# Will this change to a Trainium2 kernel pass its check?

The kernel runs 3 model parts in a row (sana, mpt1b, qwenmoe) on the 8 cores of one Trainium2 chip. It is written with Tile and Bass and kept as a source tree under src/, which a build step joins into one file. The check builds it, runs it in the instruction-level simulator with the race detector on, and compares the outputs with a reference. The source before the change passes.

## The change

~~~diff
--- a/src/common/arena.py
+++ b/src/common/arena.py
@@ -27,7 +27,7 @@
         for other, a, b, f, l in self.placed:
             assert hi <= a or b <= lo or last < f or l < first, f"{name} and {other} share bytes"
         self.placed.append((name, lo, hi, first, last))
-        self.made.append((self.nc.alloc_sbuf_tensor_at(name, list(shape), dtype, offset=self.base + lo), last))
+        self.made.append((self.nc.alloc_sbuf_tensor_at(name, list(shape), dtype, offset=self.base + lo), first, last))
         return self.made[-1][0]
 class Shelf:
     def __init__(self, arena, region, offset=0):
--- a/src/common/banks.py
+++ b/src/common/banks.py
@@ -4,6 +4,7 @@
     def __init__(self, nc, es, i):
         self.t = es.enter_context(nc.psum_tensor(f"bank{i}", [128, 512], F32))
         self.free = ()
+        self.used = False
     @property
     def f32(self):
         return self.t[:]
@@ -17,5 +18,6 @@
         bank = self.banks[self.i % len(self.banks)]
         self.i += 1
         wait(pe, *bank.free)
+        bank.used = True
         return bank
 
--- a/src/common/consts.py
+++ b/src/common/consts.py
@@ -7,7 +7,7 @@
     def __init__(self, e, shelf):
         nc, pool, dve = e.nc, e.pool, e.dve
         self.identf = shelf.put("identf", [P, P], F32, 0, 6)
-        self.ident = shelf.put("ident", [P, P], BF, 0, 6)
+        self.ident = shelf.put("ident", [P, P], BF, 0, 7)
         self.ones = shelf.put("ones", [P, P], BF, 0, 6)
         self.blocks = shelf.put("blocks", [P, P], F32, 0, 1)
         self.eps = shelf.put("eps", [P, 2], F32, 0, 6)
--- a/src/common/env.py
+++ b/src/common/env.py
@@ -15,6 +15,9 @@
         self.wide = Ring(banks[4:8])
         self.stream = Stream(tc)
         self.exchange = Exchange(tc)
-    def tensors(self, phase):
-        return [t[:] for t, last in self.arena.made if last >= phase] + [b.t[:] for b in self.banks]
+    def begin(self):
+        for bank in self.banks:
+            bank.used = False
+    def tensors(self, first, last):
+        return [t[:] for t, a, b in self.arena.made if a <= last and b >= first] + [b.t[:] for b in self.banks if b.used]
 
--- a/src/mpt1b/order.py
+++ b/src/mpt1b/order.py
@@ -4,7 +4,6 @@
     e, c, m = k.e, k.c, k.m
     Gm = prepare.make_G(e, m, k.more, "mpt1b_g_m", [m.G_read])
     down = lambda *pieces: [prepare.load_down(e, m, k.ins, i, [*k.free_sana, e.pe.at()]) for i in pieces]
-    keys = lambda *pieces: [qprep.load_keys(e, k.q, k.ins, i, [e.pe.at()]) for i in pieces]
     down(0, 1)
     QK, T, S, X, here, M, C, x2 = {}, {}, {}, {}, {}, {}, {}, {}
     def scored(t):
@@ -16,11 +15,11 @@
     for t in range(3):
         M[t] = columns.merged(e, c, m, t, x[t])
         QK[t] = qkv.queries_keys(e, c, m, t, x[t], k.gw_qkv, M[t], [lambda: scored(t - 1)] if t else [])
-        down(2 * t + 2) if t < 2 else keys(0)
+        down(2 * t + 2)
         qkv.values(e, m, t, M[t], [lambda: mixed(t - 1)] if t else [])
-        down(2 * t + 3) if t < 2 else keys(1)
+        down(2 * t + 3) if t < 2 else None
     scored(2)
-    down(6, 7)
+    down(7)
     gw = prepare.fold(e, m, "up", [Gm])
     def residual(t, *calls):
         y = attend.residual(e, m, t, k.p.y0[:, t + 1, 0:256], here[t], calls)
@@ -29,21 +28,22 @@
     residual(0)
     mixed(2)
     residual(1, lambda: send(0))
-    keys(2)
     residual(2, lambda: send(1))
-    keys(3)
     send(2)
     return x2, gw
 def first_tile(k, x2, gw):
     e, c, m, q = k.e, k.c, k.m, k.q
-    qprep.load_query(e, q, k.ins, [e.pe.at()])
+    for i in range(4):
+        qprep.load_keys(e, q, k.ins, i, [e.pe.at()])
+    qprep.load_query(e, q, k.ins, [])
     k.M = [columns.merged(e, c, m, 3, x2[0])]
-    k.H = {0: mlp.hidden(e, c, m, 0, x2[0], gw, k.M[0])}
+    H = mlp.hidden(e, c, m, 0, x2[0], gw, k.M[0])
     k.y0.send(k.p.y0_all, k.p.y0[:], [k.y0_made, x2[2]])
     qprep.load_weights(e, q, k.ins, [e.pe.at()])
     e.nc.scalar.preload_act_table_set(k.ROOTS)
     k.M += [columns.merged(e, c, m, 3 + t, x2[t]) for t in (1, 2)]
-    k.part = mlp.parts(e, m, 0, mlp.turned(e, c, m, 0, k.H[0]))
+    k.part = mlp.parts(e, m, 0, mlp.turned(e, c, m, 0, H))
+    k.H = [mlp.hidden(e, c, m, 1, x2[1], gw, k.M[1])]
     k.y0.finish()
 def last(k, t, here):
     y = mlp.summed(k.e, k.c, k.m, t, here)
--- a/src/mpt1b/plan.py
+++ b/src/mpt1b/plan.py
@@ -6,40 +6,39 @@
         a, self.mine = e.arena, mine
         self.w_qkv = a.place("mw_qkv", "M", 0, [P, KT, 3 * COLS], BF, 0, 3)
         self.w_o = a.place("mw_o", "M", 24576, [P, KT, COLS], BF, 0, 3)
-        self.w_up = a.place("mw_up", "D", 0, [P, KT, HIDDEN], BF, 1, 5)
+        self.w_up = a.place("mw_up", "D", 20736, [P, KT, HIDDEN], BF, 1, 5)
         self.w_down = a.place("mw_down", "E", 0, [P, HT, D], BF, 3, 6)
         self.xT = [a.place(f"mxT{t}", "XT", 4608 * (5 + t), [P, KT, P], BF, 3, 3) for t in range(TILES)]
-        self.x2T = [a.place(f"mx2T{t}", "XT", 4608 * (5 + t), [P, KT, P], BF, 4, 5 if t else 4) for t in range(TILES)]
+        self.x2T = [a.place(f"mx2T{t}", "XT", 4608 * (5 + t), [P, KT, P], BF, 4, 4 + t // 2) for t in range(TILES)]
         self.mixT = [a.place(f"mmixT{t}", "XT", 4608 * (1 + t), [P, KT, P], BF, 3, 3) for t in range(TILES)]
-        self.got = [a.place(f"mgot{t}", "XT", 4608 * (1 + t), [P, 8, COLS], BF, 4, 6 if t else 5) for t in range(TILES)]
-        self.y1_all = [a.place(f"y1_all{t}", "XT", 4608 * i, [P, 8, COLS], BF, 6 if t else 5, 6) for t, i in enumerate((5, 1, 7))]
+        self.got = [a.place(f"mgot{t}", "XT", 4608 * (1 + t), [P, 8, COLS], BF, 4, 5 + t) for t in range(TILES)]
+        self.y1_all = [a.place(f"y1_all{t}", "XT", 4608 * i, [P, 8, COLS], BF, 5 + t, 6 + t // 2) for t, i in enumerate((5, 1, 7))]
         self.part = [a.place(f"mpart{i}", "XT", 4608 * 4 * i, [P, D], BF, 4, 6) for i in range(2)]
-        s = Shelf(a, "D", 40960)
+        s, end = Shelf(a, "D", 8192), Shelf(a, "D", 53504)
         self.qkN = [s.put(f"mqkN{i}", [P, 2 * COLS], BF, 3, 3) for i in range(2)]
         self.vN = s.put("mvN", [P, TILES, COLS], BF, 3, 3)
         self.qkT = s.put("mqkT", [P, 4, T], BF, 3, 3)
         self.s = [s.put(f"ms{h}", [P, T], F32, 3, 3) for h in range(2)]
         self.p = [s.put(f"mp{h}", [P, T], BF, 3, 3) for h in range(2)]
-        self.pT = [s.put(f"mpT{h}", [P, T], BF, 3, 3) for h in range(2)]
-        self.bias = s.put("mbias", [P, 2, T], F32, 1, 3)
-        s = Shelf(a, "D", 40960)
+        self.bias = end.put("mbias", [P, 2, T], F32, 1, 3)
+        self.pT = [x.put(f"mpT{h}", [P, T], BF, 3, 3) for h, x in enumerate((s, end))]
+        self.gap, self.hide = (a.place(f"m{n}", "D", 8192 + at, [P, w], F32, 1, 1) for n, at, w in (("gap", 0, T), ("hide", 1536, P)))
+        s = Shelf(a, "D", 8192)
         self.hid = [s.put(f"mhid{i}", [P, HIDDEN], BF, 4, 6) for i in range(2)]
         self.hidT = [s.put(f"mhidT{i}", [P, HT, P], BF, 4, 6) for i in range(2)]
-        self.gap = a.place("mgap", "D", 40960, [P, T], F32, 1, 1)
-        self.hide = a.place("mhide", "D", 40960 + 1536, [P, P], F32, 1, 1)
         s = small
-        self.x2 = s.put("mx2", [P, TILES, COLS], F32, 3, 6)
-        self.y1 = s.put("my1", [P, TILES, COLS], BF, 5, 6)
+        self.x2 = s.put("mx2", [P, TILES, COLS], F32, 3, 7)
+        self.y1 = s.put("my1", [P, TILES, COLS], BF, 5, 7)
         self.xc = [s.put(f"mxc{i}", [P, COLS], BF, 2, 3) for i in range(2)]
         self.own = s.put("mown", [P, 2, COLS], BF, 0, 3)
         self.slope_bf = s.put("mslope_bf", [P, 2], BF, 0, 2)
         self.slope = s.put("mslope", [P, 4], F32, 0, 2)
         self.stat = [s.put(f"mstat{i}", [P, 8], F32, 2, 3) for i in range(2 * TILES)]
         self.stats = [s.put(f"mstats{i}", [P, 8, 8], F32, 2, 4) for i in range(2 * TILES)]
-        self.tmp = [s.put(f"mtmp{i}", [P, 8], F32, 2, 5 if i > TILES else 4) for i in range(2 * TILES)]
+        self.tmp = [s.put(f"mtmp{i}", [P, 8], F32, 2, 4 + i // 5) for i in range(2 * TILES)]
         self.red = [s.put(f"mred{h}", [P, 8], F32, 3, 3) for h in range(2)]
-        self.md = [s.put(f"mmd{i}", [P, P], BF, 0, 5 if i else 4) for i in range(TILES)]
-        self.rows = [s.put(f"mrows{i}", [P, P], BF, 2, 5 if i > TILES else 4) for i in range(2 * TILES)]
+        self.md = [s.put(f"mmd{i}", [P, P], BF, 0, 4 + i // 2) for i in range(TILES)]
+        self.rows = [s.put(f"mrows{i}", [P, P], BF, 2, 4 + i // 5) for i in range(2 * TILES)]
         self.G = s.put("mG", [P, 17, 32], BF, 0, 3)
         s = Shelf(a, "W", 24576)
         self.gw_qkv = s.put("mgw_qkv", [P, 3 * COLS], BF, 3, 3)
--- a/src/mpt1b/prepare.py
+++ b/src/mpt1b/prepare.py
@@ -12,9 +12,9 @@
     for i, n in enumerate("qkv"):
         e.stream.put(f"m_{n}", [rows_of(m.w_qkv[:, :, COLS * i:COLS * i + COLS], I[f"mpt1b_w_{n}"])])
     e.stream.put("m_o", [rows_of(m.w_o[:], I["mpt1b_w_o"])])
-def load_up(e, m, I, k, after):
-    m.up_loads.append(f"m_up{k}")
-    e.stream.put(m.up_loads[-1], [(m.w_up[:, i, :], I["mpt1b_w_up"][P * i:P * i + P, :]) for i in (2 * k, 2 * k + 1)], after)
+def load_up(e, m, I, first, last, after):
+    m.up_loads.append(f"m_up{first}")
+    e.stream.put(m.up_loads[-1], [(m.w_up[:, i, :], I["mpt1b_w_up"][P * i:P * i + P, :]) for i in range(first, last)], after)
 def load_down(e, m, I, k, after):
     m.down_loads.append(f"m_down{k}")
     e.stream.put(m.down_loads[-1], [(m.w_down[:, k, :], I["mpt1b_w_down"][P * k:P * k + P, :])], after)
--- a/src/qwenmoe/plan.py
+++ b/src/qwenmoe/plan.py
@@ -8,18 +8,19 @@
         self.w_q = a.place("qw_q", "W", 16384, [P, KT, COLS], BF, 4, 6)
         self.w_kv = a.place("qw_kv", "M", 0, [P, KT, 2, COLS], BF, 4, 6)
         self.vals = a.place("qvals", "M", 16384, [P, PAIRS, 2, P], BF, 5, 6)
-        self.w_o = a.place("qw_o", "D", 32768, [P, KT, COLS], BF, 1, 6)
+        self.w_o = a.place("qw_o", "D", 0, [P, KT, COLS], BF, 1, 6)
         s = Shelf(a, "W", 28160)
         self.b3 = s.put("qb3", [B, 3 * COLS], BF, 3, 6)
         self.cs = s.put("qcs", [B, 2, 64], BF, 3, 6)
-        s = Shelf(a, "D", 49152)
+        s = Shelf(a, "D", 16384)
         self.qkv = s.put("qqkv", [B, 3 * COLS], F32, 4, 6)
-        self.rot = s.put("qrot", [B, 4, 2, 64], F32, 4, 6)
-        self.sin = s.put("qsin", [B, 4, 2, 64], F32, 4, 6)
         self.mine = s.put("qmine", [P, 2, B], BF, 4, 6)
         self.xT = s.put("qxT", [P, KT, B], BF, 4, 6)
         self.mixT = s.put("qmixT", [P, KT, B], BF, 4, 6)
-        s = Shelf(a, "D")
+        s = Shelf(a, "D", 53504)
+        self.rot = s.put("qrot", [B, 4, 2, 64], F32, 4, 6)
+        self.sin = s.put("qsin", [B, 4, 2, 64], F32, 4, 6)
+        s = Shelf(a, "D", 20736)
         self.xg = s.put("qxg", [P, KT, B], BF, 6, 6)
         self.sq = s.put("qsq", [P, KT, B], BF, 6, 6)
         self.sc = s.put("qsc", [B, 2, S + 1], F32, 6, 6)
--- a/src/sana/loads.py
+++ b/src/sana/loads.py
@@ -12,20 +12,18 @@
 def matrix(dst, w, cols):
     rest = w[2048:2240, cols].rearrange("(p j) n -> j p n", j=2)
     return [(dst[:, 0:16, :], w[0:2048, cols].rearrange("(k p) n -> p k n", p=P)), *((dst[0:96, 16 + j, :], rest[j]) for j in range(2))]
-def split(dst, w, cuts):
-    return [x for cols, at, n in cuts.parts for x in matrix(dst[:, :, at:at + n], w, cols)]
-def mix_order(dst, w, cuts):
-    main, rest = [], []
-    for cols, at, n in cuts.parts:
-        d, v = dst[:, :, at:at + n], w[:, cols]
-        f = v[0:7 * HEADS, :].rearrange("(r f) n -> r f n", f=HEADS)
-        pairs = d[:, 0:14, :].rearrange("p (r j) n -> p r j n", j=2)
-        main += [(pairs[:, :, j, :], f[:, P * j:P * j + P, :].rearrange("r p n -> p r n")) for j in range(2)]
-        main += [(d[64:112, 14, :], v[2016:2064, :]), (d[112:128, 14, :], v[2064:2080, :]), (d[:, 15, :], v[2080:2208, :])]
-        for r in range(8):
-            first = HEADS * r + 256 if r < 7 else 2208
-            rest.append((d[16 * r:16 * r + 16, 16:18, :], v[first:first + 32, :].rearrange("(j p) n -> p j n", p=16)))
-    return main, rest
+def part(dst, w, cuts, i):
+    cols, at, n = cuts.parts[i]
+    return matrix(dst[:, :, at:at + n], w, cols)
+def mix_order(dst, w, cuts, i):
+    cols, at, n = cuts.parts[i]
+    d, v = dst[:, :, at:at + n], w[:, cols]
+    f = v[0:7 * HEADS, :].rearrange("(r f) n -> r f n", f=HEADS)
+    pairs = d[:, 0:14, :].rearrange("p (r j) n -> p r j n", j=2)
+    main = [(pairs[:, :, j, :], f[:, P * j:P * j + P, :].rearrange("r p n -> p r n")) for j in range(2)]
+    main += [(d[64:112, 14, :], v[2016:2064, :]), (d[112:128, 14, :], v[2064:2080, :]), (d[:, 15, :], v[2080:2208, :])]
+    first = [HEADS * r + 256 for r in range(7)] + [2208]
+    return main, [(d[16 * r:16 * r + 16, 16:18, :], v[x:x + 32, :].rearrange("(j p) n -> p j n", p=16)) for r, x in enumerate(first)]
 def row(dst, v, cuts):
     return [(dst[:, at:at + n], v[cols].unsqueeze(0).to_broadcast((dst.shape[0], n))) for cols, at, n in cuts.parts]
 def columns(dst, x, cuts):
--- a/src/sana/mlp.py
+++ b/src/sana/mlp.py
@@ -40,7 +40,7 @@
     return e.exchange.send(f"x2{t}", [stats, *spread(p, slot, p.xt[4 + t])], slot, [m, (e.dve, centred)])
 def fold_up(e, p, ready):
     nc = e.nc
-    e.stream.wait(nc.tensor, "s_mup")
+    e.stream.wait(nc.tensor, "s_mup", "s_mup_rest")
     wait(nc.tensor, *ready)
     bank = e.side.take(nc.tensor)
     out = bank.f32[:, 0:COLS]
@@ -73,7 +73,7 @@
     return e.exchange.send(f"hid{t}", spread(p, slot, p.xt[t]), slot, [m])
 def output(e, c, p, t, arrived, meanwhile=()):
     nc, v, src = e.nc, e.nc.vector, p.xt[t]
-    e.stream.wait(nc.tensor, "s_mdown")
+    e.stream.wait(nc.tensor, "s_mdown", "s_mdown_rest")
     wait(nc.tensor, arrived, p.one[t])
     bank = e.acc.take(nc.tensor)
     out = bank.f32[:, 0:COLS]
--- a/src/sana/order.py
+++ b/src/sana/order.py
@@ -15,7 +15,9 @@
     k.more.turn(e, c)
     G = prepare.make_G(e, p, k.more)
     ready(2), head("k", 2), head("v", 0), head("v", 1, lambda: ready(3))
+    mprep.load_up(e, m, k.ins, 0, 8, [(e.dve, N[3])])
     head("v", 2), head("k", 3), head("v", 3)
+    mprep.load_up(e, m, k.ins, 8, 16, [A["k", 3]])
     here = {}
     divided = lambda t: N.__setitem__(t, state.divided(e, p, t, [A["q", t], ksum]))
     turned = lambda t: qT.__setitem__(t, state.queries(e, c, p, t, N[t]))
@@ -37,19 +39,16 @@
     return here, lambda: mixed(3)
 def tail(k, here, mixed):
     e, c, p, m = k.e, k.c, k.p, k.m
-    up = lambda i: mprep.load_up(e, m, k.ins, i, [e.pe.at()])
     e.stream.wait(e.nc.vector, "s_xo", "m_own")
     C, x2, M, H, hid, x = {}, {}, {}, {}, {}, {}
     send = lambda t: x2.__setitem__(t, mlp.send_residual(e, c, p, t, C[t]))
     for t in range(4):
         C[t] = mlp.residual(e, c, p, t, here[t], [lambda: send(t - 1)] if t else [mixed])
-        up(t)
     k.alibi = mprep.alibi(e, m, k.phase0)
     M = {t: mlp.merged(e, c, p, t, x2[t]) for t in range(2)}
     sent = lambda t: hid.__setitem__(t, mlp.send_hidden(e, c, p, t, H[t]))
     for t in range(4):
         H[t] = mlp.hidden(e, c, p, t, x2[t], k.gw, M[t], [lambda: sent(t - 1)] if t else [lambda: send(3)])
-        up(4 + t)
         if t == 1:
             e.nc.scalar.preload_act_table_set(k.ROOTS)
             M |= {t: mlp.merged(e, c, p, t, x2[t]) for t in (2, 3)}
--- a/src/sana/plan.py
+++ b/src/sana/plan.py
@@ -4,9 +4,9 @@
 class Plan:
     def __init__(self, e, small):
         a = e.arena
-        self.w = {m: a.place(f"sw_{m}", "D", 10368 * i, [P, KT, HEADS], BF, 0, 0) for i, m in enumerate("kvq")}
-        self.x = a.place("sx", "D", 31104, [P, TILES, D], BF, 0, 0)
-        self.xn = [a.place(f"sxn{i}", "D", 49024 + 4480 * i, [P, D], BF, 0, 0) for i in range(2)]
+        self.w = {m: a.place(f"sw_{m}", "D", at, [P, KT, HEADS], BF, 0, 0) for m, at in (("q", 0), ("v", 10368), ("k", 47616))}
+        self.x = a.place("sx", "D", 20736, [P, TILES, D], BF, 0, 0)
+        self.xn = [a.place(f"sxn{i}", "D", 38656 + 4480 * i, [P, D], BF, 0, 0) for i in range(2)]
         self.w |= {m: a.place(f"sw_{m}", "W", 10080 * i, [P, KT, COLS], BF, 0, 2) for i, m in enumerate(("o", "mup", "mdown"))}
         self.xt = [a.place(f"xt{i}", "XT", 4608 * i, [P, KT, P], BF, 0, 2) for i in range(8)]
         s = Shelf(a, "E")
--- a/src/sana/prepare.py
+++ b/src/sana/prepare.py
@@ -1,6 +1,6 @@
 from src.common.consts import ALU
 from src.common.ticks import wait
-from src.sana.loads import Slices, columns, matrix, mix_order, row, split
+from src.sana.loads import Slices, columns, matrix, mix_order, part, row
 def first_loads(e, p, I, gains):
     nc, put = e.nc, e.stream.put
     cuts = e.cuts = Slices(nc, nc.sync)
@@ -11,18 +11,19 @@
     tile(0), gains.load(e, p.gain_rows, p.gain_ends, "sp"), tile(1), mat("k"), tile(2), mat("v"), tile(3), mat("q")
 def late_loads(e, p, I):
     zero = e.dve.mark(e.nc.vector.memset(p.w["o"][0:64, 14, :], 0.0))
-    main, _ = mix_order(p.w["o"], I["sana_w_o"], e.cuts)
-    e.stream.put("s_o", main, [(e.dve, zero)])
+    p.zero = e.dve, zero
+    e.stream.put("s_o", mix_order(p.w["o"], I["sana_w_o"], e.cuts, 0)[0], [p.zero])
     for m in ("mup", "mdown"):
-        bias = [(p.w[m][96:97, 16, at:at + n], I[f"sana_b_{m}"][cols].unsqueeze(0)) for cols, at, n in e.cuts.parts] if m == "mdown" else []
-        e.stream.put(f"s_{m}", split(p.w[m], I[f"sana_w_{m}"], e.cuts) + bias)
-def small_loads(e, p, I):
-    here = Slices(e.nc, e.nc.gpsimd)
-    put = lambda name, pairs: e.stream.put(name, pairs, queue="pool")
+        e.stream.put(f"s_{m}", part(p.w[m], I[f"sana_w_{m}"], e.cuts, 0))
+def small_loads(e, p, I, here):
+    put = lambda name, pairs, after=(): e.stream.put(name, pairs, after, queue="pool")
     put("s_b_out", [x for i, m in enumerate(("o", "mup")) for x in row(p.b_out[:, i, :], I[f"sana_b_{m}"], here)])
     put("s_xo", columns(p.xo, I["sana_x"], here) + row(p.gm[:], I["sana_g_m"], here))
-    put("s_o_rest", mix_order(p.w["o"], I["sana_w_o"], here)[1])
-    return here
+    (_, wide), (main, narrow) = (mix_order(p.w["o"], I["sana_w_o"], here, i) for i in range(2))
+    put("s_o_rest", main + wide + narrow, [p.zero])
+    put("s_mup_rest", part(p.w["mup"], I["sana_w_mup"], here, 1))
+    bias = [(p.w["mdown"][96:97, 16, at:at + n], I["sana_b_mdown"][cols].unsqueeze(0)) for cols, at, n in here.parts]
+    put("s_mdown_rest", part(p.w["mdown"], I["sana_w_mdown"], here, 1) + bias)
 def make_G(e, p, gains):
     g, pool = e.nc.gpsimd, e.pool
     g.memset(p.own[:], 1.0)
--- a/src/schedule.py
+++ b/src/schedule.py
@@ -9,6 +9,7 @@
 from src.qwenmoe import attend as qattend, order as qwenmoe, prepare as qprep, tokens
 from src.qwenmoe.plan import Plan as QwenPlan
 from src.sana import order as sana, prepare
+from src.sana.loads import Slices
 from src.sana.plan import Plan as SanaPlan
 FIRST = ("sana_g_a", "sana_b_a")
 MORE = ("sana_g_m", "sana_b_m", "mpt1b_g_a", "mpt1b_g_m", "qwenmoe_g_a")
@@ -29,7 +30,9 @@
         prepare.first_loads(e, p, ins, self.gains)
         self.more.load(e, p.more_rows, p.more_ends, "pool")
         prepare.late_loads(e, p, ins)
-        mprep.small_loads(e, self.m, ins, prepare.small_loads(e, p, ins))
+        here = Slices(e.nc, e.nc.gpsimd)
+        mprep.small_loads(e, self.m, ins, here)
+        prepare.small_loads(e, p, ins, here)
         mprep.load_attention(e, self.m, ins)
         prepare.clear(e, p)
         mprep.start(e, self.m)
@@ -39,24 +42,23 @@
     def second(self):
         e, c, m, q = self.e, self.c, self.m, self.q
         qprep.load_values(e, q, self.ins, [])
-        H = [mmlp.hidden(e, c, m, 1, self.x2[1], self.gw, self.M[1])]
         self.keys = [qprep.turn_keys(e, c, q, i) for i in range(8)][6:]
         x = tokens.handed_over(e, c, q, m.y1, mpt1b.last(self, 0, self.part))
-        H.append(mmlp.hidden(e, c, m, 2, self.x2[2], self.gw, self.M[2]))
+        self.H.append(mmlp.hidden(e, c, m, 2, self.x2[2], self.gw, self.M[2]))
         self.read = [e.pe.at()]
         e.nc.scalar.preload_act_table_set(self.ROOTS)
-        s = qwenmoe.Steps(self, x)
+        s, h = qwenmoe.Steps(self, x), mmlp.turned(e, c, m, 1, self.H[0])
         s.project()
-        h = mmlp.turned(e, c, m, 1, H[0])
-        here = [mmlp.parts(e, m, 1, h, [[], [s.query], [s.score], [s.soften]])]
-        h = mmlp.turned(e, c, m, 2, H[1])
-        here.append(mmlp.parts(e, m, 2, h, [[], [s.weigh], [s.mix], []]))
-        mpt1b.last(self, 1, here[0])
-        y = qattend.output(e, c, q, s.here)
-        self.y2.send(q.y2_all[:], q.y2[:], [y])
-        mpt1b.last(self, 2, here[1])
+        here = mmlp.parts(e, m, 1, h, [[], [s.query], [s.score], [s.soften]])
+        h = mmlp.turned(e, c, m, 2, self.H[1])
+        self.part = mmlp.parts(e, m, 2, h, [[], [s.weigh], [s.mix], []])
+        mpt1b.last(self, 1, here)
+        self.y2.send(q.y2_all[:], q.y2[:], [qattend.output(e, c, q, s.here)])
         self.y1.finish()
         self.y2.finish()
+    def third(self):
+        mpt1b.last(self, 2, self.part)
+        self.y1.finish()
         self.e.exchange.finish()
     def end(self, sem):
         nc = self.e.nc
@@ -76,11 +78,18 @@
                 part = k.p.y0_all[:, r - 1] if r else k.p.y0[:]
                 nc.sync.dma_start(out=y0[:, :, 256 * r:256 * r + 256], in_=part[:, :, 0:256])
                 nc.sync.dma_start(out=y0[:, :, 2048 + 24 * r:2072 + 24 * r], in_=part[:, :, 256:280])
-        done, end = {}, tc.alloc_semaphore("end")
+        y1 = lambda t: nc.sync.dma_start(out=outs[1][128 * t:128 * t + 128, :].rearrange("p (r n) -> p r n", r=8), in_=k.m.y1_all[t][:])
+        done, end = {}, tc.alloc_semaphore("end2")
         with tc.tile_critical(name="second", done=done):
+            k.e.begin()
             k.second()
-            done[end, k.end(end)] = k.e.tensors(5)
-        for t in range(3):
-            nc.sync.dma_start(out=outs[1][128 * t:128 * t + 128, :].rearrange("p (r n) -> p r n", r=8), in_=k.m.y1_all[t][:])
+            done[end, k.end(end)] = k.e.tensors(5, 6)
+        y1(0), y1(1)
         nc.sync.dma_start(out=outs[2][:, :].rearrange("p (r n) -> p r n", r=8), in_=k.q.y2_all[:])
+        done, end = {}, tc.alloc_semaphore("end3")
+        with tc.tile_critical(name="third", done=done):
+            k.e.begin()
+            k.third()
+            done[end, k.end(end)] = k.e.tensors(7, 7)
+        y1(2)
 
~~~

## Review

The diff splits one critical section in src/schedule.py into "second" and "third" and moves the call of last for MPT-1B's tile 2 into "third". What is set up in lines 1-80 of src/schedule.py, and what does end signal?

~~~text
$ cat -n src/schedule.py | sed -n '1,80p'
1	from contextlib import ExitStack
2	from src.common.arena import Shelf
3	from src.common.consts import Consts
4	from src.common.env import Env
5	from src.common.gains import Gains
6	from src.common.outputs import Home, Spread
7	from src.mpt1b import mlp as mmlp, order as mpt1b, prepare as mprep
8	from src.mpt1b.plan import Plan as MptPlan
9	from src.qwenmoe import attend as qattend, order as qwenmoe, prepare as qprep, tokens
10	from src.qwenmoe.plan import Plan as QwenPlan
11	from src.sana import order as sana, prepare
12	from src.sana.plan import Plan as SanaPlan
13	FIRST = ("sana_g_a", "sana_b_a")
14	MORE = ("sana_g_m", "sana_b_m", "mpt1b_g_a", "mpt1b_g_m", "qwenmoe_g_a")
15	class Stack:
16	    ROOTS = "natural_log_exp_and_others"
17	    def __init__(self, tc, es, ins):
18	        self.ins, self.e = ins, Env(tc, es)
19	        self.shelf = Shelf(self.e.arena, "S")
20	        self.y0, self.y1, self.y2 = Home(self.e, "y0"), Spread(self.e, "y1"), Spread(self.e, "y2")
21	    def start(self):
22	        e, ins = self.e, self.ins
23	        e.nc.scalar.preload_act_table_set(self.ROOTS)
24	        self.c = Consts(e, self.shelf)
25	        self.gains, self.more = (Gains(e, self.shelf, n, [(v, ins[v]) for v in vs], l) for n, vs, l in (("gains", FIRST, 0), ("more_gains", MORE, 6)))
26	        p = self.p = SanaPlan(e, self.shelf)
27	        self.m, self.q = MptPlan(e, self.shelf, p.mine), QwenPlan(e)
28	        self.q.ident16 = self.c.ident[0:16, 0:16]
29	        prepare.first_loads(e, p, ins, self.gains)
30	        self.more.load(e, p.more_rows, p.more_ends, "pool")
31	        prepare.late_loads(e, p, ins)
32	        mprep.small_loads(e, self.m, ins, prepare.small_loads(e, p, ins))
33	        mprep.load_attention(e, self.m, ins)
34	        prepare.clear(e, p)
35	        mprep.start(e, self.m)
36	    def first(self):
37	        self.x2, self.gw = mpt1b.attention(self, sana.tail(self, *sana.attention(self)))
38	        mpt1b.first_tile(self, self.x2, self.gw)
39	    def second(self):
40	        e, c, m, q = self.e, self.c, self.m, self.q
41	        qprep.load_values(e, q, self.ins, [])
42	        H = [mmlp.hidden(e, c, m, 1, self.x2[1], self.gw, self.M[1])]
43	        self.keys = [qprep.turn_keys(e, c, q, i) for i in range(8)][6:]
44	        x = tokens.handed_over(e, c, q, m.y1, mpt1b.last(self, 0, self.part))
45	        H.append(mmlp.hidden(e, c, m, 2, self.x2[2], self.gw, self.M[2]))
46	        self.read = [e.pe.at()]
47	        e.nc.scalar.preload_act_table_set(self.ROOTS)
48	        s = qwenmoe.Steps(self, x)
49	        s.project()
50	        h = mmlp.turned(e, c, m, 1, H[0])
51	        here = [mmlp.parts(e, m, 1, h, [[], [s.query], [s.score], [s.soften]])]
52	        h = mmlp.turned(e, c, m, 2, H[1])
53	        here.append(mmlp.parts(e, m, 2, h, [[], [s.weigh], [s.mix], []]))
54	        mpt1b.last(self, 1, here[0])
55	        y = qattend.output(e, c, q, s.here)
56	        self.y2.send(q.y2_all[:], q.y2[:], [y])
57	        mpt1b.last(self, 2, here[1])
58	        self.y1.finish()
59	        self.y2.finish()
60	        self.e.exchange.finish()
61	    def end(self, sem):
62	        nc = self.e.nc
63	        for engine in (nc.tensor, nc.scalar, nc.vector, nc.gpsimd, nc.sync):
64	            engine.drain().then_inc(sem, 1)
65	        return 5
66	def run(tc, ins, outs):
67	    nc = tc.nc
68	    with ExitStack() as es:
69	        k = Stack(tc, es, ins)
70	        with tc.tile_critical(name="first"):
71	            k.start()
72	            k.first()
73	        y0 = outs[0][:, :].rearrange("(t p) d -> p t d", p=128)
74	        with tc.If(nc.sync.partition_id() == 0):
75	            for r in range(8):
76	                part = k.p.y0_all[:, r - 1] if r else k.p.y0[:]
77	                nc.sync.dma_start(out=y0[:, :, 256 * r:256 * r + 256], in_=part[:, :, 0:256])
78	                nc.sync.dma_start(out=y0[:, :, 2048 + 24 * r:2072 + 24 * r], in_=part[:, :, 256:280])
79	        done, end = {}, tc.alloc_semaphore("end")
80	        with tc.tile_critical(name="second", done=done):
~~~

src/schedule.py lines 56-60 show y1.finish once, and line 20 makes y1 and y2 Spread objects from src/common/outputs.py; lines 61-65 show end drains five engines. The output DMAs of the second section lie beyond line 80. In the change y1.finish is called twice. What counts does Spread.finish wait for, on which engines, and does it survive a second call?

~~~text
$ cat -n src/common/outputs.py | sed -n '1,60p'
1	from concourse.replica_groups import get_cc_xor_peer_info
2	from src.common.ticks import Tick, wait
3	ENGINES, PIECES = 8, 4
4	def few(mask):
5	    bits = [i for i in range(16) if mask >> i & 1][:ENGINES]
6	    assert len(bits) == ENGINES
7	    return sum(1 << i for i in bits)
8	class Home:
9	    def __init__(self, e, name):
10	        self.e = e
11	        self.sent, self.arrive = Tick(e.tc, f"{name}_sent"), Tick(e.tc, f"{name}_here", fresh=True)
12	    def send(self, dst, src, ready):
13	        g = self.e.nc.gpsimd
14	        wait(g, *ready)
15	        for arm in g.switch_core_id(n=128):
16	            r = arm.logical % 8
17	            if r:
18	                peer = get_cc_xor_peer_info(arm.logical, r)
19	                for i in range(PIECES):
20	                    rows = slice(32 * ((i + r) % PIECES), 32 * ((i + r) % PIECES) + 32)
21	                    g.remote_dma(dst[rows, r - 1], src[rows], self.arrive.sem, self.sent.sem, peer.peer_pid, peer.peer_routing_id, few(peer.peer_dma_mask))
22	                g.sem_inc(self.arrive.sem, 7 * PIECES * ENGINES)
23	            else:
24	                g.sem_inc(self.sent.sem, PIECES * ENGINES)
25	        self.sent.n += PIECES * ENGINES
26	        self.arrive.n += 7 * PIECES * ENGINES
27	    def finish(self):
28	        wait(self.e.nc.gpsimd, self.arrive.at(), self.sent.at())
29	class Spread:
30	    def __init__(self, e, name):
31	        self.e = e
32	        self.sent, self.arrive = Tick(e.tc, f"{name}_sent"), Tick(e.tc, f"{name}_here", fresh=True)
33	    def send(self, dst, src, ready):
34	        g = self.e.nc.gpsimd
35	        wait(g, *ready)
36	        op = g.remote_dma_broadcast_einops(dst, src, remote_sem=self.arrive.sem, local_sem=self.sent.sem, repeat="R p n -> S p R n")
37	        self.arrive.n += op.ins.remote_sem_inc()
38	        self.sent.n += g.remote_dma_broadcast_local_sem_inc
39	    def finish(self):
40	        wait(self.e.nc.gpsimd, self.arrive.at(), self.sent.at())
~~~

src/common/outputs.py lines 29-40 show finish makes the Pool engine wait for the counts of arrive and sent issued so far, so a second call is legal, yet the first would wait after two sends while peers might be on their third send. Does last in src/mpt1b/order.py, whose call for tile 2 the change moves to the third section, hold anything ordering a peer's third y1 send after every core's receipt of the first two?

~~~text
$ cat -n src/mpt1b/order.py | sed -n '1,55p'
1	from src.mpt1b import attend, columns, mlp, prepare, qkv
2	from src.qwenmoe import prepare as qprep
3	def attention(k, x):
4	    e, c, m = k.e, k.c, k.m
5	    Gm = prepare.make_G(e, m, k.more, "mpt1b_g_m", [m.G_read])
6	    down = lambda *pieces: [prepare.load_down(e, m, k.ins, i, [*k.free_sana, e.pe.at()]) for i in pieces]
7	    keys = lambda *pieces: [qprep.load_keys(e, k.q, k.ins, i, [e.pe.at()]) for i in pieces]
8	    down(0, 1)
9	    QK, T, S, X, here, M, C, x2 = {}, {}, {}, {}, {}, {}, {}, {}
10	    def scored(t):
11	        T[t] = qkv.turned(e, c, m, t, QK[t])
12	        S[t] = [attend.scores(e, m, t, h, [T[t], k.alibi]) for h in range(2)]
13	    def mixed(t):
14	        X[t] = [attend.turned(e, c, m, t, h, S[t][h]) for h in range(2)]
15	        here[t] = attend.mixed(e, c, m, t, X[t])
16	    for t in range(3):
17	        M[t] = columns.merged(e, c, m, t, x[t])
18	        QK[t] = qkv.queries_keys(e, c, m, t, x[t], k.gw_qkv, M[t], [lambda: scored(t - 1)] if t else [])
19	        down(2 * t + 2) if t < 2 else keys(0)
20	        qkv.values(e, m, t, M[t], [lambda: mixed(t - 1)] if t else [])
21	        down(2 * t + 3) if t < 2 else keys(1)
22	    scored(2)
23	    down(6, 7)
24	    gw = prepare.fold(e, m, "up", [Gm])
25	    def residual(t, *calls):
26	        y = attend.residual(e, m, t, k.p.y0[:, t + 1, 0:256], here[t], calls)
27	        C[t] = columns.centred(e, m, 3 + t, m.x2[:, t, :], y)
28	    send = lambda t: x2.__setitem__(t, columns.send(e, c, m, 3 + t, m.x2T[t], C[t]))
29	    residual(0)
30	    mixed(2)
31	    residual(1, lambda: send(0))
32	    keys(2)
33	    residual(2, lambda: send(1))
34	    keys(3)
35	    send(2)
36	    return x2, gw
37	def first_tile(k, x2, gw):
38	    e, c, m, q = k.e, k.c, k.m, k.q
39	    qprep.load_query(e, q, k.ins, [e.pe.at()])
40	    k.M = [columns.merged(e, c, m, 3, x2[0])]
41	    k.H = {0: mlp.hidden(e, c, m, 0, x2[0], gw, k.M[0])}
42	    k.y0.send(k.p.y0_all, k.p.y0[:], [k.y0_made, x2[2]])
43	    qprep.load_weights(e, q, k.ins, [e.pe.at()])
44	    e.nc.scalar.preload_act_table_set(k.ROOTS)
45	    k.M += [columns.merged(e, c, m, 3 + t, x2[t]) for t in (1, 2)]
46	    k.part = mlp.parts(e, m, 0, mlp.turned(e, c, m, 0, k.H[0]))
47	    k.y0.finish()
48	def last(k, t, here):
49	    y = mlp.summed(k.e, k.c, k.m, t, here)
50	    k.y1.send(k.m.y1_all[t][:], k.m.y1[:, t, :], [y])
51	    return y
~~~

src/mpt1b/order.py lines 48-51 show last as summed, then a y1 send, with no handshake of its own; whether summed holds one those lines do not show. Hazard one is a semaphore race on y1_here: its wait after two sends can be met by a peer's third. This grep asks where exchange sends, waits and Ticks stand across src.

~~~text
$ grep -rnE 'exchange\.|class Tick|fresh|\.finish\(|class Exchange|def summed|def parts|def wait|alloc_semaphore' src
src/mpt1b/mlp.py:33:def parts(e, m, t, ready, between=((),) * 4):
src/mpt1b/mlp.py:38:    slot = e.exchange.slot()
src/mpt1b/mlp.py:52:    here = e.exchange.send(f"part{t}", [(m.got[t][:], part[:], "rearrange", "R p (S n) -> S p R n")], slot, marks[2:])
src/mpt1b/mlp.py:53:    m.part_free[t % 2] = e.exchange.sent[slot].at()
src/mpt1b/mlp.py:55:def summed(e, c, m, t, arrived):
src/mpt1b/order.py:47:    k.y0.finish()
src/mpt1b/columns.py:12:    slot = e.exchange.slot(nc.scalar)
src/mpt1b/columns.py:16:    return e.exchange.send(f"m{i}", [(m.stats[i][:], m.stat[i][:], "repeat", "R p s -> S p R s"),
src/mpt1b/attend.py:41:    slot = e.exchange.slot(nc.scalar)
src/mpt1b/attend.py:45:    return e.exchange.send(f"mmix{t}", [(m.mixT[t][:], m.mine[slot][:], "repeat", "R p j t -> S p (R j) t")], slot, [(e.act, k)])
src/qwenmoe/tokens.py:12:    slot = e.exchange.slot()
src/qwenmoe/tokens.py:13:    return e.exchange.send("qx", [(q.xT[:], q.mine[:], "repeat", "R p j b -> S p (R j) b")], slot, [(e.dve, k)])
src/qwenmoe/attend.py:70:    return e.exchange.send("qmix", [(q.mixT[:], q.mix[:], "repeat", "R p j b -> S p (R j) b")], e.exchange.slot(), [(e.dve, k)])
src/sana/mix.py:10:    slot = e.exchange.slot(s)
src/sana/mix.py:16:    return e.exchange.send(f"mix{t}", [(dst[:, 0:16, :], mine[:], "repeat", "R p j t -> S p (R j) t"),
src/sana/mlp.py:11:    slot = e.exchange.slot(engine)
src/sana/mlp.py:40:    return e.exchange.send(f"x2{t}", [stats, *spread(p, slot, p.xt[4 + t])], slot, [m, (e.dve, centred)])
src/sana/mlp.py:73:    return e.exchange.send(f"hid{t}", spread(p, slot, p.xt[t]), slot, [m])
src/sana/order.py:64:    k.free_sana = [e.pe.at(), e.act.at(), e.dve.at(), *(s.at() for s in e.exchange.sent)]
src/schedule.py:58:        self.y1.finish()
src/schedule.py:59:        self.y2.finish()
src/schedule.py:60:        self.e.exchange.finish()
src/schedule.py:79:        done, end = {}, tc.alloc_semaphore("end")
src/common/outputs.py:11:        self.sent, self.arrive = Tick(e.tc, f"{name}_sent"), Tick(e.tc, f"{name}_here", fresh=True)
src/common/outputs.py:32:        self.sent, self.arrive = Tick(e.tc, f"{name}_sent"), Tick(e.tc, f"{name}_here", fresh=True)
src/common/stream.py:6:        self.ring = [[tc.alloc_semaphore(f"{name}{i}"), 0] for i in range(depth)]
src/common/stream.py:26:    def wait(self, engine, *names):
src/common/exchange.py:2:class Exchange:
src/common/exchange.py:14:        arrive = Tick(self.tc, f"arrive_{name}", fresh=True)
src/common/ticks.py:1:class Tick:
src/common/ticks.py:2:    def __init__(self, tc, name, fresh=False):
src/common/ticks.py:3:        self.sem, self.n = tc.alloc_semaphore(name, fresh=fresh), 0
src/common/ticks.py:10:def wait(engine, *marks):
~~~

The grep points to src/common/exchange.py, where line 14 takes a Tick arrive_{name} per send, while outputs.py line 32 has a single Tick y1_here for three sends. Parts of tile 2 leave in mlp.parts (src/mpt1b/mlp.py:52), which stays in the second section ahead of the y1 send of tile 1. What do send and finish in src/common/exchange.py wait for, and do they handshake across cores?

~~~text
$ cat -n src/common/exchange.py | sed -n '1,40p'
1	from src.common.ticks import Tick, wait
2	class Exchange:
3	    def __init__(self, tc, slots=4):
4	        self.tc, self.g = tc, tc.nc.gpsimd
5	        self.sent = [Tick(tc, f"sent{i}") for i in range(slots)]
6	        self.turn = 0
7	    def slot(self, *engines):
8	        i = self.turn % len(self.sent)
9	        self.turn += 1
10	        for eng in engines:
11	            wait(eng, self.sent[i].at())
12	        return i
13	    def send(self, name, parts, slot, ready):
14	        arrive = Tick(self.tc, f"arrive_{name}", fresh=True)
15	        wait(self.g, *ready)
16	        for dst, src, how, pattern in parts:
17	            op = self.g.remote_dma_broadcast_einops(dst, src, remote_sem=arrive.sem, local_sem=self.sent[slot].sem, **{how: pattern})
18	            arrive.n += op.ins.remote_sem_inc()
19	            self.sent[slot].n += self.g.remote_dma_broadcast_local_sem_inc
20	        return arrive.at()
21	    def finish(self):
22	        for tick in self.sent:
23	            wait(self.g, tick.at())
~~~

The grep before also named src/mpt1b/mlp.py, with parts at line 33 and summed at line 55; the change moves hidden of tile 1 into the first section and summed of tile 2 into the third. Which wait in summed ties tile 2 to the peers?

~~~text
$ cat -n src/mpt1b/mlp.py | sed -n '1,75p'
1	from src.common.consts import ACT, ALU
2	from src.common.project import project
3	from src.common.ticks import wait
4	from src.common.turn import turn
5	from src.mpt1b.columns import rows
6	from src.mpt1b.config import COLS, HT, ROWS, TILES
7	def hidden(e, c, m, t, arrived, gw, marks, meanwhile=()):
8	    nc, pe, s, r = e.nc, e.nc.tensor, e.nc.scalar, []
9	    i = TILES + t
10	    e.stream.wait(pe, *m.up_loads)
11	    wait(pe, arrived)
12	    for half in range(2):
13	        lo = 512 * half
14	        bank = e.acc.take(pe)
15	        def closing():
16	            wait(pe, gw, r[0])
17	            return [(m.rows[i][:], m.gw_up[:, lo:lo + 512])]
18	        last = project(pe, bank.f32, lambda k: m.x2T[t][:, k, :], lambda k: m.w_up[:, k, lo:lo + 512], ROWS, closing,
19	                       meanwhile if half else [lambda: r.append(rows(e, c, m, i, marks))])
20	        wait(s, (e.pe, e.pe.mark(last)), marks[1], m.hid_free[t % 2])
21	        k = e.act.mark(s.activation(out=m.hid[t % 2][:, lo:lo + 512], in_=bank.f32, func=ACT.Gelu_apprx_tanh, scale=m.tmp[i][:, 3:4]))
22	        bank.free = ((e.act, k),)
23	    return e.act, k
24	def turned(e, c, m, t, ready):
25	    hid = m.hid[t % 2]
26	    bank, mark = turn(e, c, [(hid[:, 128 * j:128 * j + 128], 128) for j in range(HT)], [ready])
27	    m.hid_free[t % 2] = mark
28	    v = e.nc.vector
29	    wait(v, mark, m.hidT_free[t % 2])
30	    k = e.dve.mark(v.tensor_copy(m.hidT[t % 2][:].rearrange("p j t -> p (j t)"), bank.bf16))
31	    bank.free = ((e.dve, k),)
32	    return e.dve, k
33	def parts(e, m, t, ready, between=((),) * 4):
34	    nc, pe = e.nc, e.nc.tensor
35	    e.stream.wait(pe, *m.down_loads)
36	    part, marks = m.part[t % 2], []
37	    wait(pe, ready)
38	    slot = e.exchange.slot()
39	    for n in range(4):
40	        for call in between[n]:
41	            call()
42	        bank = e.acc.take(pe)
43	        for k in range(HT):
44	            last = pe.matmul(bank.f32, m.hidT[t % 2][:, k, :], m.w_down[:, k, 512 * n:512 * n + 512], start=k == 0, stop=k == HT - 1)
45	        mark = e.pe.mark(last)
46	        eng, tick, copy = (nc.scalar, e.act, nc.scalar.copy) if n % 2 else (nc.vector, e.dve, nc.vector.tensor_copy)
47	        wait(eng, (e.pe, mark), m.part_free[t % 2])
48	        k = tick.mark(copy(part[:, 512 * n:512 * n + 512], bank.f32))
49	        bank.free = ((tick, k),)
50	        marks.append((tick, k))
51	    m.hidT_free[t % 2] = (e.pe, mark)
52	    here = e.exchange.send(f"part{t}", [(m.got[t][:], part[:], "rearrange", "R p (S n) -> S p R n")], slot, marks[2:])
53	    m.part_free[t % 2] = e.exchange.sent[slot].at()
54	    return here
55	def summed(e, c, m, t, arrived):
56	    nc, pe, v = e.nc, e.nc.tensor, e.nc.vector
57	    wait(pe, arrived)
58	    bank = e.acc.take(pe)
59	    out = bank.f32[:, 0:COLS]
60	    for r in range(8):
61	        last = pe.matmul(out, c.ident[:], m.got[t][:, r, :], start=r == 0, stop=r == 7)
62	    wait(v, (e.pe, e.pe.mark(last)))
63	    k = e.dve.mark(v.tensor_tensor(out=m.y1[:, t, :], in0=out, in1=m.x2[:, t, :], op=ALU.add))
64	    bank.free = ((e.dve, k),)
65	    return e.dve, k
~~~

Exchange lines 13-20 make a fresh arrival semaphore per send and return its mark, with no return handshake; mlp.py lines 55-61 tie summed to the parts of one tile, which schedule.py lines 53-54 send before the y1 send of tile 1. Nothing read orders a peer's third y1 send after this core's first finish. Which pages in docs say how the detector judges a wait that a later remote increment could also meet?

~~~text
$ grep -rnE 'semaphore race|race detect|[Rr]ace.*semaphore|semaphore.*race|fresh|increment.*(order|before|concurrent)|remote.*(order|arriv)' docs
(library or docs, not printed)
~~~

The grep pointed to docs/trainium-docs/programming-models/02-tile.md lines 135 and 180, on entry and exit of critical sections and on handshakes with other cores, and to 05-dma-engines.md line 152, where the later of two DMAs under way at once on the same semaphore can help to meet the wait for the earlier one. The question for 02-tile.md is what done orders for the third section.

~~~text
$ cat -n docs/trainium-docs/programming-models/02-tile.md | sed -n '128,184p'
(library or docs, not printed)
~~~

For sections with done=, 02-tile.md line 156 says that Tile holds a remote DMA of the section back until what came before on any tensor of its body is done, and line 174 leaves it to the kernel to order increments from other cores, by a handshake in the body. That leaves hazard one without a cross-core order. Where does lib/concourse define a semaphore race?

~~~text
$ grep -rnE '[Ss]emaphore ?[Rr]ace|SemRace|SemaphoreRace|semaphore_race' lib/concourse
(library or docs, not printed)
~~~

The grep pointed to lib/concourse/race_detector.pyi line 42 as the class, without yet giving the rule for extra increments. Hazard one leaves two possible outcomes: a semaphore race at the wait in outputs.py line 40, or a data race on y1_all[1] at the output DMA behind it. What does the stub around line 42 say that the detector checks at a wait?

~~~text
$ cat -n lib/concourse/race_detector.pyi | sed -n '1,75p'
(library or docs, not printed)
~~~

The stub names SemaphoreRace as a kind of RaceCondition; those lines did not show the rule at a wait. Hazard two is bytes: in the diff w_up at D 20736 overlaps sx (D 20736), sxn (D 38656) and sw_k (D 47616), and load_up waits on N[3] and A["k",3]. What do N and A hold at the load_up hunks of src/sana/order.py?

~~~text
$ cat -n src/sana/order.py | sed -n '1,66p'
1	from src.mpt1b import columns, prepare as mprep
2	from src.qwenmoe import prepare as qprep
3	from src.sana import inputs, mix, mlp, prepare, qkv, state
4	def attention(k):
5	    e, c, p, m = k.e, k.c, k.p, k.m
6	    T, A, qT, N = {}, {}, {}, {}
7	    head = lambda n, t, *calls: A.__setitem__((n, t), qkv.head_columns(e, c, p, n, t, T[t], calls))
8	    normed = lambda t: N.__setitem__(t, inputs.normed(e, c, p, t))
9	    def ready(t):
10	        T[t] = inputs.turned(e, c, p, k.gains, t, N[t])
11	        if t < 2:
12	            normed(t + 2)
13	    normed(0), k.gains.turn(e, c), normed(1)
14	    ready(0), ready(1), head("k", 0), head("k", 1)
15	    k.more.turn(e, c)
16	    G = prepare.make_G(e, p, k.more)
17	    ready(2), head("k", 2), head("v", 0), head("v", 1, lambda: ready(3))
18	    head("v", 2), head("k", 3), head("v", 3)
19	    here = {}
20	    divided = lambda t: N.__setitem__(t, state.divided(e, p, t, [A["q", t], ksum]))
21	    turned = lambda t: qT.__setitem__(t, state.queries(e, c, p, t, N[t]))
22	    mixed = lambda t: here.__setitem__(t, mix.mixed(e, p, t, [bd, qT[t]]))
23	    head("q", 0)
24	    bd, ksum = state.states(e, c, p, [A["k", 3], A["v", 3]])
25	    divided(0)
26	    head("q", 1, lambda: turned(0))
27	    divided(1)
28	    head("q", 2, lambda: mixed(0), lambda: turned(1))
29	    divided(2)
30	    head("q", 3, lambda: mixed(1), lambda: turned(2))
31	    divided(3)
32	    k.phase0 = [e.pe.at()]
33	    e.stream.wait(e.nc.tensor, "s_b_out")
34	    mixed(2)
35	    k.gw = mlp.fold_up(e, p, [G])
36	    turned(3)
37	    return here, lambda: mixed(3)
38	def tail(k, here, mixed):
39	    e, c, p, m = k.e, k.c, k.p, k.m
40	    up = lambda i: mprep.load_up(e, m, k.ins, i, [e.pe.at()])
41	    e.stream.wait(e.nc.vector, "s_xo", "m_own")
42	    C, x2, M, H, hid, x = {}, {}, {}, {}, {}, {}
43	    send = lambda t: x2.__setitem__(t, mlp.send_residual(e, c, p, t, C[t]))
44	    for t in range(4):
45	        C[t] = mlp.residual(e, c, p, t, here[t], [lambda: send(t - 1)] if t else [mixed])
46	        up(t)
47	    k.alibi = mprep.alibi(e, m, k.phase0)
48	    M = {t: mlp.merged(e, c, p, t, x2[t]) for t in range(2)}
49	    sent = lambda t: hid.__setitem__(t, mlp.send_hidden(e, c, p, t, H[t]))
50	    for t in range(4):
51	        H[t] = mlp.hidden(e, c, p, t, x2[t], k.gw, M[t], [lambda: sent(t - 1)] if t else [lambda: send(3)])
52	        up(4 + t)
53	        if t == 1:
54	            e.nc.scalar.preload_act_table_set(k.ROOTS)
55	            M |= {t: mlp.merged(e, c, p, t, x2[t]) for t in (2, 3)}
56	    qprep.load_out(e, k.q, k.ins, k.phase0)
57	    Ga = mprep.make_G(e, m, k.more, "mpt1b_g_a", [])
58	    gone = lambda t: x.__setitem__(t, columns.send(e, c, m, t, m.xT[t], C[t]))
59	    for t in range(4):
60	        y = mlp.output(e, c, p, t, hid[t], [lambda: gone(t - 2)] if t > 1 else [lambda: sent(3)] if t == 0 else [])
61	        if t > 0:
62	            C[t - 1] = columns.centred(e, m, t - 1, p.y0[:, t, 0:256], y)
63	    e.nc.scalar.preload_act_table_set(k.ROOTS)
64	    k.free_sana = [e.pe.at(), e.act.at(), e.dve.at(), *(s.at() for s in e.exchange.sent)]
65	    k.gw_qkv = mprep.fold(e, m, "qkv", [Ga])
66	    gone(2)
~~~

src/sana/order.py lines 8-13 show N[3] comes from inputs.normed(3), called inside ready(1); line 18 makes A["k",3] a qkv.head_columns result after ready(3). w_up rows 0 to 7 start at D 20736, on the sx bytes. Which engines read sx and sxn in src/sana/inputs.py, and does the returned DVE mark of normed cover every sx access in that file?

~~~text
$ cat -n src/sana/inputs.py | sed -n '1,60p'
1	from src.common.consts import ACT, ALU, P
2	from src.common.norm import roots
3	from src.common.ticks import wait
4	from src.sana.config import EPS_COL, KT, ROWS
5	def normed(e, c, p, t):
6	    nc, v, dve = e.nc, e.nc.vector, e.dve
7	    x, bn, tmp, xn = p.x[:, t, :], p.bn[t % 2], p.tmp[t], p.xn[t % 2]
8	    e.stream.wait(v, f"x{t}")
9	    for i in range(5):
10	        m = dve.mark(v.bn_stats(out=bn[:, i, :], in_=x[:, 448 * i:448 * i + 448]))
11	    wait(v, (dve, m))
12	    got = dve.mark(v.bn_aggr(out=tmp[:, 0:2], in_=bn[:].rearrange("p i s -> p (i s)")))
13	    wait(nc.scalar, (dve, got))
14	    root = roots(e, tmp[:, 1:2], c.eps[:, EPS_COL:EPS_COL + 1], tmp[:, 2:3], tmp[:, 3:4])
15	    wait(v, (e.act, root), p.xn_free[t % 2])
16	    return dve.mark(v.tensor_scalar(out=xn[:], in0=x, scalar1=tmp[:, 0:1], scalar2=tmp[:, 3:4], op0=ALU.subtract, op1=ALU.mult))
17	SHARES = ((0, 5, "act"), (5, 10, "act"), (10, KT, "dve"))
18	def turned(e, c, p, gains, t, ready):
19	    nc, pe, xn, out, marks = e.nc, e.nc.tensor, p.xn[t % 2], p.xt[4 + t], []
20	    wait(pe, (e.dve, ready))
21	    for lo, hi, who in SHARES:
22	        bank = e.wide.take(pe)
23	        for k in range(lo, hi):
24	            src = xn[:, P * k:P * k + P] if k < 16 else xn[:, 2048:2240].rearrange("p (f j) -> p f j", j=2)[:, :, k - 16]
25	            last = pe.transpose(bank.bf16[0:ROWS[k], P * (k - lo):P * (k - lo) + P], src, c.ident[:])
26	        eng, tick = (nc.scalar, e.act) if who == "act" else (nc.vector, e.dve)
27	        m = e.pe.mark(last)
28	        wait(eng, (e.pe, m), (e.dve, gains.made))
29	        for k in range(lo, hi):
30	            r = ROWS[k]
31	            o, i = out[0:r, k, :], bank.bf16[0:r, P * (k - lo):P * (k - lo) + P]
32	            g, b = gains.column("sana_g_a", k, r), gains.column("sana_b_a", k, r)
33	            if who == "act":
34	                last = nc.scalar.activation(out=o, in_=i, func=ACT.Identity, bias=b, scale=g)
35	            else:
36	                last = nc.vector.tensor_scalar(out=o, in0=i, scalar1=g, scalar2=b, op0=ALU.mult, op1=ALU.add)
37	        bank.free = ((tick, tick.mark(last)),)
38	        marks.append(bank.free[0])
39	    p.xn_free[t % 2] = (e.pe, m)
40	    return marks[1:]
~~~

src/sana/inputs.py lines 8-16 show sx read by DVE, with the last read carrying the mark that normed returns, so N[3] covers w_up rows 0 to 7 over sx. xn_free (line 39) is a PE mark ahead of the tile-3 key head. The run is to show whether the detector reports the wait on y1_here in outputs.py line 40.

## Verdict

1. The change splits the second section: y1 sends of tiles 0 and 1, y2.send, y1.finish and y2.finish stay; the third y1 send and another y1.finish follow in a new section.
2. Before, finish (outputs.py:39-40) ran after three sends (schedule.py:44, 54, 57, 58), so y1_here had to reach the total of every increment it would get.
3. Now the first finish waits for two sends' count on the same y1_here, made once per Spread (outputs.py:32). A fast core A can send tile 2 while core B is still short of core C's tile 1; A's increment can then meet B's wait.
4. Ordering sought: summed (mlp.py:57) waits for part2, which peers send before tile 1's y1 send. Of the peers' sends, A's own finishes prove only the arrivals at A; peers issue y2 before their y1.finish. The exchange (exchange.py:13-20) has no handshake back. For sections with done=, 02-tile.md leaves the order of increments from other cores to the kernel, by a handshake in the body. Nothing closes this hazard. A too-early DMA of y1_all[1] would be its consequence.
5. w_up over sx, sxn and sw_k: N[3] covers sx (inputs.py:10-16); A["k",3] follows the tile-3 transposes (order.py:17-18). What head_columns marks was not read, so sxn and sw_k stay open, likely safe.
6. The sana loads' split parts and key loads were not opened beyond the diff; open, low weight.
7. The third y1 send likely makes the detector report a semaphore race.

Forecast: semaphore race.

## The check

~~~text
tile_stack_sana_mpt1b_qwenmoe.py: 39 modules, 1475 lines
E   concourse.bass_interp.WorkerRaceCondition: Worker process crashed during simulation: 1 (exit code 1), 2 (exit code 1), 3 (exit code 1), 4 (exit code 1), 5 (exit code 1), 6 (exit code 1), 7 (exit code 1), 8 (exit code 1)
E   Worker 1 raised bass_rust.SemaphoreRace: core 3 (I-4033) increments semaphore 124:y1_here from 34 to 36 and is ordered neither after Pool (I-4007)'s wait for it >= 32 nor after core 0 (I-3481) (incremented it to 2), core 3 (I-3481) (incremented it to 4), core 7 (I-3481) (incremented it to 6), core 2 (I-3481) (incremented it to 8), core 4 (I-3481) (incremented it to 10), core 5 (I-3481) (incremented it to 12), core 6 (I-3481) (incremented it to 14), core 1 (I-3481) (incremented it to 16), core 3 (I-3979) (incremented it to 18), core 4 (I-3979) (incremented it to 20), core 7 (I-3979) (incremented it to 22), core 2 (I-3979) (incremented it to 24), core 5 (I-3979) (incremented it to 26), core 1 (I-3979) (incremented it to 28), core 0 (I-3979) (incremented it to 30), core 6 (I-3979) (incremented it to 32), which that wait counted: on hardware it may land first and be what that wait saw instead.
E   (The other workers' errors are in this exception's `raised`, and on stderr.)
1 failed
~~~

## Finding the cause

The check names core 3's I-4033 raising y1_here from 34 to 36, unordered after a Pool wait (I-4007) for 32, which counted eight increments of I-3481 and eight of I-3979. That matches the shared Spread counter across two finishes. How do the changed lines of src/schedule.py read around the y1 Spread, second, third and the two sections?

~~~text
$ cat -n src/schedule.py | sed -n '16,95p'
16	class Stack:
17	    ROOTS = "natural_log_exp_and_others"
18	    def __init__(self, tc, es, ins):
19	        self.ins, self.e = ins, Env(tc, es)
20	        self.shelf = Shelf(self.e.arena, "S")
21	        self.y0, self.y1, self.y2 = Home(self.e, "y0"), Spread(self.e, "y1"), Spread(self.e, "y2")
22	    def start(self):
23	        e, ins = self.e, self.ins
24	        e.nc.scalar.preload_act_table_set(self.ROOTS)
25	        self.c = Consts(e, self.shelf)
26	        self.gains, self.more = (Gains(e, self.shelf, n, [(v, ins[v]) for v in vs], l) for n, vs, l in (("gains", FIRST, 0), ("more_gains", MORE, 6)))
27	        p = self.p = SanaPlan(e, self.shelf)
28	        self.m, self.q = MptPlan(e, self.shelf, p.mine), QwenPlan(e)
29	        self.q.ident16 = self.c.ident[0:16, 0:16]
30	        prepare.first_loads(e, p, ins, self.gains)
31	        self.more.load(e, p.more_rows, p.more_ends, "pool")
32	        prepare.late_loads(e, p, ins)
33	        here = Slices(e.nc, e.nc.gpsimd)
34	        mprep.small_loads(e, self.m, ins, here)
35	        prepare.small_loads(e, p, ins, here)
36	        mprep.load_attention(e, self.m, ins)
37	        prepare.clear(e, p)
38	        mprep.start(e, self.m)
39	    def first(self):
40	        self.x2, self.gw = mpt1b.attention(self, sana.tail(self, *sana.attention(self)))
41	        mpt1b.first_tile(self, self.x2, self.gw)
42	    def second(self):
43	        e, c, m, q = self.e, self.c, self.m, self.q
44	        qprep.load_values(e, q, self.ins, [])
45	        self.keys = [qprep.turn_keys(e, c, q, i) for i in range(8)][6:]
46	        x = tokens.handed_over(e, c, q, m.y1, mpt1b.last(self, 0, self.part))
47	        self.H.append(mmlp.hidden(e, c, m, 2, self.x2[2], self.gw, self.M[2]))
48	        self.read = [e.pe.at()]
49	        e.nc.scalar.preload_act_table_set(self.ROOTS)
50	        s, h = qwenmoe.Steps(self, x), mmlp.turned(e, c, m, 1, self.H[0])
51	        s.project()
52	        here = mmlp.parts(e, m, 1, h, [[], [s.query], [s.score], [s.soften]])
53	        h = mmlp.turned(e, c, m, 2, self.H[1])
54	        self.part = mmlp.parts(e, m, 2, h, [[], [s.weigh], [s.mix], []])
55	        mpt1b.last(self, 1, here)
56	        self.y2.send(q.y2_all[:], q.y2[:], [qattend.output(e, c, q, s.here)])
57	        self.y1.finish()
58	        self.y2.finish()
59	    def third(self):
60	        mpt1b.last(self, 2, self.part)
61	        self.y1.finish()
62	        self.e.exchange.finish()
63	    def end(self, sem):
64	        nc = self.e.nc
65	        for engine in (nc.tensor, nc.scalar, nc.vector, nc.gpsimd, nc.sync):
66	            engine.drain().then_inc(sem, 1)
67	        return 5
68	def run(tc, ins, outs):
69	    nc = tc.nc
70	    with ExitStack() as es:
71	        k = Stack(tc, es, ins)
72	        with tc.tile_critical(name="first"):
73	            k.start()
74	            k.first()
75	        y0 = outs[0][:, :].rearrange("(t p) d -> p t d", p=128)
76	        with tc.If(nc.sync.partition_id() == 0):
77	            for r in range(8):
78	                part = k.p.y0_all[:, r - 1] if r else k.p.y0[:]
79	                nc.sync.dma_start(out=y0[:, :, 256 * r:256 * r + 256], in_=part[:, :, 0:256])
80	                nc.sync.dma_start(out=y0[:, :, 2048 + 24 * r:2072 + 24 * r], in_=part[:, :, 256:280])
81	        y1 = lambda t: nc.sync.dma_start(out=outs[1][128 * t:128 * t + 128, :].rearrange("p (r n) -> p r n", r=8), in_=k.m.y1_all[t][:])
82	        done, end = {}, tc.alloc_semaphore("end2")
83	        with tc.tile_critical(name="second", done=done):
84	            k.e.begin()
85	            k.second()
86	            done[end, k.end(end)] = k.e.tensors(5, 6)
87	        y1(0), y1(1)
88	        nc.sync.dma_start(out=outs[2][:, :].rearrange("p (r n) -> p r n", r=8), in_=k.q.y2_all[:])
89	        done, end = {}, tc.alloc_semaphore("end3")
90	        with tc.tile_critical(name="third", done=done):
91	            k.e.begin()
92	            k.third()
93	            done[end, k.end(end)] = k.e.tensors(7, 7)
94	        y1(2)
~~~

The message shows the count 32 reached by two sends of eight cores, so a counter per finish would part the third send from it. A third Spread would take two further semaphores, the arrival one with fresh=True (src/common/outputs.py line 32). On which lines does lib/concourse/tile.py name fresh?

~~~text
$ grep -rnE fresh lib/concourse/tile.py
(library or docs, not printed)
~~~

src/schedule.py lines 57 and 61 finish the one y1 Spread of line 21; the fresh grep named only lines 358 and 2080 of lib/concourse/tile.py, which do not settle where allocation must happen, so that stays unread. Splitting y1 into two Spreads touches each user of the attribute. Which lines in src use y1 of the Stack?

~~~text
$ grep -rnE '\by1\b' src
src/mpt1b/mlp.py:63:    k = e.dve.mark(v.tensor_tensor(out=m.y1[:, t, :], in0=out, in1=m.x2[:, t, :], op=ALU.add))
src/mpt1b/order.py:50:    k.y1.send(k.m.y1_all[t][:], k.m.y1[:, t, :], [y])
src/mpt1b/plan.py:31:        self.y1 = s.put("my1", [P, TILES, COLS], BF, 5, 7)
src/qwenmoe/tokens.py:5:def handed_over(e, c, q, y1, ready):
src/qwenmoe/tokens.py:6:    bank, mark = turn(e, c, [(y1[0:32, 0, P * j:P * j + P], P) for j in range(2)], [ready])
src/schedule.py:21:        self.y0, self.y1, self.y2 = Home(self.e, "y0"), Spread(self.e, "y1"), Spread(self.e, "y2")
src/schedule.py:46:        x = tokens.handed_over(e, c, q, m.y1, mpt1b.last(self, 0, self.part))
src/schedule.py:57:        self.y1.finish()
src/schedule.py:61:        self.y1.finish()
src/schedule.py:81:        y1 = lambda t: nc.sync.dma_start(out=outs[1][128 * t:128 * t + 128, :].rearrange("p (r n) -> p r n", r=8), in_=k.m.y1_all[t][:])
src/schedule.py:87:        y1(0), y1(1)
src/schedule.py:94:        y1(2)
~~~

The grep shows the Stack's y1 used at src/mpt1b/order.py line 50 and src/schedule.py lines 21, 57 and 61; the y1 of tokens.py and mlp.py is the tile my1. Two Spreads, one per finish, separate the counts. Does the kernel pass when tiles 0 and 1 use one and tile 2 the other?

The message names core 3's third y1 send (I-4033), which raises y1_here from 34 to 36, and a Pool wait for 32 (I-4007). The eight I-3481 and eight I-3979 increments of 2 make that 32: two sends from eight cores. src/schedule.py:57 finishes y1 after tiles 0 and 1, and line 60 sends tile 2 on the same counter, made once at line 21. A peer that has left its own finish may send tile 2 while this core still lacks another peer's tile 1; nothing orders its increment after this core's wait. The change set it off by moving last(2) into the third section behind an intermediate finish. Before, a single finish counted all three sends.

~~~diff
--- a/src/mpt1b/order.py
+++ b/src/mpt1b/order.py
@@ -47,6 +47,6 @@
     k.y0.finish()
 def last(k, t, here):
     y = mlp.summed(k.e, k.c, k.m, t, here)
-    k.y1.send(k.m.y1_all[t][:], k.m.y1[:, t, :], [y])
+    k.y1[t // 2].send(k.m.y1_all[t][:], k.m.y1[:, t, :], [y])
     return y
 
--- a/src/schedule.py
+++ b/src/schedule.py
@@ -18,7 +18,8 @@
     def __init__(self, tc, es, ins):
         self.ins, self.e = ins, Env(tc, es)
         self.shelf = Shelf(self.e.arena, "S")
-        self.y0, self.y1, self.y2 = Home(self.e, "y0"), Spread(self.e, "y1"), Spread(self.e, "y2")
+        self.y0, self.y2 = Home(self.e, "y0"), Spread(self.e, "y2")
+        self.y1 = [Spread(self.e, "y1"), Spread(self.e, "y1_last")]
     def start(self):
         e, ins = self.e, self.ins
         e.nc.scalar.preload_act_table_set(self.ROOTS)
@@ -54,11 +55,11 @@
         self.part = mmlp.parts(e, m, 2, h, [[], [s.weigh], [s.mix], []])
         mpt1b.last(self, 1, here)
         self.y2.send(q.y2_all[:], q.y2[:], [qattend.output(e, c, q, s.here)])
-        self.y1.finish()
+        self.y1[0].finish()
         self.y2.finish()
     def third(self):
         mpt1b.last(self, 2, self.part)
-        self.y1.finish()
+        self.y1[1].finish()
         self.e.exchange.finish()
     def end(self, sem):
         nc = self.e.nc
~~~

The semaphore race on y1_here should go, because the first finish counts just tiles 0 and 1 and the second a semaphore of its own. The kernel likely passes; the hazards left open, such as w_up over sxn and sw_k, could still show.

~~~text
tile_stack_sana_mpt1b_qwenmoe.py: 39 modules, 1476 lines
Relative error of output 0 in the simulator: 2.710e-03
Relative error of output 1 in the simulator: 4.012e-03
Relative error of output 2 in the simulator: 4.808e-03
1 passed
~~~

The fix was run again with one part left out at a time (lines of the changed kernel):
- src/mpt1b/order.py:50: needed; without it: E   AttributeError: 'list' object has no attribute 'send'
- src/schedule.py:21: needed; without it: E   TypeError: 'common_outputs__Spread' object is not subscriptable
- src/schedule.py:57: needed; without it: E   AttributeError: 'list' object has no attribute 'finish'
- src/schedule.py:61: needed; without it: E   AttributeError: 'list' object has no attribute 'finish'

## Why

In src/schedule.py the change calls y1.finish after the y1 sends of tiles 0 and 1, and sends tile 2 in the third section through the same Spread, which has one arrival semaphore, y1_here (src/common/outputs.py:32). Pool's wait for 32 counted sixteen increments of 2, two from each of the eight cores. The failing run names core 3's I-4033, an increment from 34 to 36 ordered neither after that wait nor after those sixteen increments. With tile 2 on a second y1 Spread, y1_last, and nothing else changed, the kernel passed.

In these runs, the wait on y1 arrivals failed when a peer's later send could still raise its semaphore unordered, and held when it counted every send made on that semaphore, as in the source before the change and the version that passed.

Read before the verdict: src/schedule.py:1-80, src/common/outputs.py:1-60, src/mpt1b/order.py:1-55, src/common/exchange.py:1-40, src/mpt1b/mlp.py:1-75, docs/trainium-docs/programming-models/02-tile.md:128-184, lib/concourse/race_detector.pyi:1-75, src/sana/order.py:1-66, src/sana/inputs.py:1-60.
